# Will this change to a Trainium2 kernel pass its check?

The kernel runs 4 model parts in a row (deberta, fastc, griffin, zamba) on the 8 cores of one Trainium2 chip. It is written with Tile and Bass and kept as a source tree under src/, which a build step joins into one file. The check builds it, runs it in the instruction-level simulator with the race detector on, and compares the outputs with a reference. The source before the change passes.

## The change

~~~diff
--- a/src/deberta/qkv.py
+++ b/src/deberta/qkv.py
@@ -33,32 +33,36 @@
     f = slice(384 * half, 384 * half + 384)
     dst = ws.view(FIRST + load, C, D)[:, :, f]
     k.nc.sync.dma_start(out=dst, in_=src[:, f].rearrange("(c p) n -> p c n", p=128)).then_inc(k.got[8 + 2 * load + half], 16)
-def keys_queries(k, n, ws, done):
+def keys(k, n, ws, done):
     p, a, v, g = n
-    nc, b8 = k.nc, k["stat"][:, 56:62]
+    nc = k.nc
     nc.tensor.wait_ge(k.dve, v)
     for half in range(2):
-        m, at = slice(3 * half, 3 * half + 3), 3 * half
         half_ready(k, WK, half)
         ps = by_feature(k, ws.view(FIRST + WK, C, D), half, EDGE, OWN, half)
         if half == 0:
             turn_vectors(k, p + 1)
             nc.vector.wait_ge(k.dve, v + 1)
-            nc.vector.tensor_scalar(out=b8, in0=k["cols0"][:, 6:12], scalar1=0.125, scalar2=None, op0=ALU.mult).then_inc(k.dve, 1)
-        bias = k["cols0"][:, m].unsqueeze(2).to_broadcast([128, 3, OWN])
-        nc.vector.wait_ge(k.pe, p + 1 + at)
+        bias = k["cols0"][:, 3 * half : 3 * half + 3].unsqueeze(2).to_broadcast([128, 3, OWN])
+        nc.vector.wait_ge(k.pe, p + 1 + 2 * half)
         nc.vector.tensor_tensor(out=k[f"keys_own{half}"][:], in0=ps, in1=bias, op=ALU.add).then_inc(k.dve, 1)
-        done[(k.dve, v + 3 + 3 * half)] = [k[f"keys_own{half}"][:]]
+        done[(k.dve, v + 2 + half)] = [k[f"keys_own{half}"][:]]
+    return p + 3, a, v + 3, g
+def queries(k, n, ws):
+    p, a, v, g = n
+    nc, b8 = k.nc, k["stat"][:, 56:62]
+    nc.vector.tensor_scalar(out=b8, in0=k["cols0"][:, 6:12], scalar1=0.125, scalar2=None, op0=ALU.mult).then_inc(k.dve, 1)
+    nc.vector.wait_ge(k.dve, v + 1)
+    for half in range(2):
         half_ready(k, WQ, half)
         ps = by_feature(k, ws.view(FIRST + WQ, C, D), half, 0, T, 4 + half)
-        bias = b8[:, m].unsqueeze(2).to_broadcast([128, 3, T])
-        nc.vector.wait_ge(k.pe, p + 3 + 2 * half)
-        nc.vector.wait_ge(k.dve, v + 2)
+        bias = b8[:, 3 * half : 3 * half + 3].unsqueeze(2).to_broadcast([128, 3, T])
+        nc.vector.wait_ge(k.pe, p + 1 + half)
         for odd in range(2):
             rows, first = slice(64 * odd, 64 * odd + 64), 6 * half + odd
             out = k["qz"][rows, first : first + 5 : 2, :]
             nc.vector.scalar_tensor_tensor(out=out, in0=ps[rows, :, ::-1], scalar=0.125, in1=bias[rows], op0=ALU.mult, op1=ALU.add).then_inc(k.dve, 1)
-    return p + 5, a, v + 8, g
+    return p + 2, a, v + 5, g
 def values(k, n, ws, done):
     p, a, v, g = n
     nc, w = k.nc, ws.view(FIRST + WV, C, D)
--- a/src/deberta/sections.py
+++ b/src/deberta/sections.py
@@ -11,22 +11,24 @@
     nc, loads = k.nc, plan.loads(k.ins)
     with section(k, "d_keys") as done:
         w = [k.ins["deberta_w_" + name] for name in "kqv"]
-        for half in range(2):
-            for i in range(2):
+        for i in (0, 2):
+            for half in range(2):
                 qkv.load(k, ws, i, half, w[i])
         k.pid_act, k.pid_sp = nc.scalar.partition_id(), nc.sync.partition_id()
         load.load_rows(k, done)
-        qkv.load(k, ws, 2, 0, w[2])
-        nc.sync.wait_ge(k.pe, 5)
+        nc.sync.wait_ge(k.pe, 4)
+        for half in range(2):
+            qkv.load(k, ws, 1, half, w[1])
         load.load_bias(k, 0)
         done[(k.got[4], 48)] = [k["pos0"][:]]
-        qkv.load(k, ws, 2, 1, w[2])
         f_load.load_small(k, done)
         n = build_consts(k)
         n = qkv.turn_x(k, n)
-        n = qkv.keys_queries(k, n, ws, done)
+        n = qkv.keys(k, n, ws, done)
         n = qkv.values(k, n, ws, done)
+        n = qkv.queries(k, n, ws)
         close(k, done, n, "ident twice rev ones ones32 half cols0 stat x16 xT qz vrows vrows2 w0 w1 w2 banks0 banks1 banks2 banks3")
+    k.cc.wait_entry_barrier(synchronizes=[k["keys0"][:]])
     for half in range(2):
         gather(k, k[f"keys{half}"][:], k[f"keys_own{half}"][:], "R p m t -> S p R m t")
     for half in range(2):
~~~

## Review

Nothing has been printed yet except the change itself, which reorders the weight loads and splits keys_queries into keys and queries. This read of src/deberta/qkv.py is to show how half_ready, by_feature, load, turn_vectors and values use semaphores and banks in the source before the change.

~~~text
$ cat -n src/deberta/qkv.py | sed -n '1,80p'
1	from concourse import mybir
2	from src.deberta.config import C, D, EDGE, FIRST, OWN, T, WK, WQ, WV
3	ALU = mybir.AluOpType
4	VECTORS = 54
5	def turn_x(k, n):
6	    p, a, v, g = n
7	    nc, ps = k.nc, k.bank16(7)[:, 0 : C * T]
8	    nc.tensor.wait_ge(k.pool, g)
9	    nc.tensor.wait_ge(k.got[0], 48)
10	    for c in range(C):
11	        mm = nc.tensor.transpose(ps[:, c * T : c * T + T], k["x16"][0:T, c * 128 : c * 128 + 128], k["ident"][0:T, 0:T])
12	    mm.then_inc(k.pe, 1)
13	    nc.vector.wait_ge(k.pe, p + 1)
14	    nc.vector.tensor_copy(out=k["xT"][:], in_=ps.rearrange("p (c t) -> p c t", t=T)).then_inc(k.dve, 1)
15	    return p + 1, a, v + 1, g
16	def turn_vectors(k, p):
17	    nc, cols = k.nc, k.bank16(6)[:, 0:VECTORS]
18	    nc.tensor.wait_ge(k.got[1], 96)
19	    nc.tensor.transpose(cols, k["vrows"][0:VECTORS, :], k["ident"][0:VECTORS, 0:VECTORS]).then_inc(k.pe, 1)
20	    nc.vector.wait_ge(k.pe, p + 1)
21	    nc.vector.tensor_copy(out=k["cols0"][:, 0:VECTORS], in_=cols).then_inc(k.dve, 1)
22	def by_feature(k, w, half, lo, n, bank):
23	    ps = k.bank(bank)[:, 0 : 3 * n].rearrange("p (m t) -> p m t", t=n)
24	    for m in range(3):
25	        for c in range(C):
26	            f = (3 * half + m) * 128
27	            mm = k.nc.tensor.matmul(ps[:, m, :], lhsT=w[:, c, f : f + 128], rhs=k["xT"][:, c, lo : lo + n], start=c == 0, stop=c == C - 1)
28	    mm.then_inc(k.pe, 1)
29	    return ps
30	def half_ready(k, load, half):
31	    k.nc.tensor.wait_ge(k.got[8 + 2 * load + half], 16)
32	def load(k, ws, load, half, src):
33	    f = slice(384 * half, 384 * half + 384)
34	    dst = ws.view(FIRST + load, C, D)[:, :, f]
35	    k.nc.sync.dma_start(out=dst, in_=src[:, f].rearrange("(c p) n -> p c n", p=128)).then_inc(k.got[8 + 2 * load + half], 16)
36	def keys_queries(k, n, ws, done):
37	    p, a, v, g = n
38	    nc, b8 = k.nc, k["stat"][:, 56:62]
39	    nc.tensor.wait_ge(k.dve, v)
40	    for half in range(2):
41	        m, at = slice(3 * half, 3 * half + 3), 3 * half
42	        half_ready(k, WK, half)
43	        ps = by_feature(k, ws.view(FIRST + WK, C, D), half, EDGE, OWN, half)
44	        if half == 0:
45	            turn_vectors(k, p + 1)
46	            nc.vector.wait_ge(k.dve, v + 1)
47	            nc.vector.tensor_scalar(out=b8, in0=k["cols0"][:, 6:12], scalar1=0.125, scalar2=None, op0=ALU.mult).then_inc(k.dve, 1)
48	        bias = k["cols0"][:, m].unsqueeze(2).to_broadcast([128, 3, OWN])
49	        nc.vector.wait_ge(k.pe, p + 1 + at)
50	        nc.vector.tensor_tensor(out=k[f"keys_own{half}"][:], in0=ps, in1=bias, op=ALU.add).then_inc(k.dve, 1)
51	        done[(k.dve, v + 3 + 3 * half)] = [k[f"keys_own{half}"][:]]
52	        half_ready(k, WQ, half)
53	        ps = by_feature(k, ws.view(FIRST + WQ, C, D), half, 0, T, 4 + half)
54	        bias = b8[:, m].unsqueeze(2).to_broadcast([128, 3, T])
55	        nc.vector.wait_ge(k.pe, p + 3 + 2 * half)
56	        nc.vector.wait_ge(k.dve, v + 2)
57	        for odd in range(2):
58	            rows, first = slice(64 * odd, 64 * odd + 64), 6 * half + odd
59	            out = k["qz"][rows, first : first + 5 : 2, :]
60	            nc.vector.scalar_tensor_tensor(out=out, in0=ps[rows, :, ::-1], scalar=0.125, in1=bias[rows], op0=ALU.mult, op1=ALU.add).then_inc(k.dve, 1)
61	    return p + 5, a, v + 8, g
62	def values(k, n, ws, done):
63	    p, a, v, g = n
64	    nc, w = k.nc, ws.view(FIRST + WV, C, D)
65	    for half in range(2):
66	        f, ps = slice(384 * half, 384 * half + 384), k.bank(2 + half)[0:OWN, 0:384]
67	        half_ready(k, WV, half)
68	        for c in range(C):
69	            mm = nc.tensor.matmul(ps, lhsT=k["xT"][:, c, EDGE : EDGE + OWN], rhs=w[:, c, f], start=c == 0, stop=c == C - 1)
70	        mm.then_inc(k.pe, 1)
71	        nc.scalar.wait_ge(k.pe, p + 1 + half)
72	        nc.scalar.copy(out=k[f"values_own{half}"][0:OWN, :], in_=ps).then_inc(k.act, 1)
73	        done[(k.act, a + 1 + half)] = [k[f"values_own{half}"][:]]
74	    return p + 2, a + 2, v, g
~~~

The lines showed k.pe as turn_x 1, then per-half increments, and that the k.pe waits of queries in the change count one per by_feature call, while the second k.pe wait of keys also counts the step of turn_vectors. This read of src/deberta/sections.py is to show the section order, the close call, the gathers and whatever stands before and after d_keys.

~~~text
$ cat -n src/deberta/sections.py | sed -n '1,80p'
1	from src.common.consts import build_consts
2	from src.common.exchange import gather, signal
3	from src.common.section import close, section
4	from src.common.vectors import load_rows
5	from src.deberta import attention, ffn, load, plan, qkv
6	from src.fastc import load as f_load
7	from src.fastc import plan as f_plan
8	from src.griffin import load as g_load
9	from src.zamba import load as z_load
10	def run(k, ws):
11	    nc, loads = k.nc, plan.loads(k.ins)
12	    with section(k, "d_keys") as done:
13	        w = [k.ins["deberta_w_" + name] for name in "kqv"]
14	        for half in range(2):
15	            for i in range(2):
16	                qkv.load(k, ws, i, half, w[i])
17	        k.pid_act, k.pid_sp = nc.scalar.partition_id(), nc.sync.partition_id()
18	        load.load_rows(k, done)
19	        qkv.load(k, ws, 2, 0, w[2])
20	        nc.sync.wait_ge(k.pe, 5)
21	        load.load_bias(k, 0)
22	        done[(k.got[4], 48)] = [k["pos0"][:]]
23	        qkv.load(k, ws, 2, 1, w[2])
24	        f_load.load_small(k, done)
25	        n = build_consts(k)
26	        n = qkv.turn_x(k, n)
27	        n = qkv.keys_queries(k, n, ws, done)
28	        n = qkv.values(k, n, ws, done)
29	        close(k, done, n, "ident twice rev ones ones32 half cols0 stat x16 xT qz vrows vrows2 w0 w1 w2 banks0 banks1 banks2 banks3")
30	    for half in range(2):
31	        gather(k, k[f"keys{half}"][:], k[f"keys_own{half}"][:], "R p m t -> S p R m t")
32	    for half in range(2):
33	        gather(k, k[f"values{half}"][:], k[f"values_own{half}"][0:96, :], "R (c i) f -> S (R i) c f", c=6)
34	    with section(k, "d_main") as done:
35	        nc.sync.wait_ge(k.scored, 1)
36	        for j in range(1, 4):
37	            load.load_bias(k, j)
38	        for i in range(3, 12):
39	            ws.load(i, loads[i], done)
40	        n = attention.attend(k, (0, 0, 0, 0))
41	        n = ffn.project(k, n, ws)
42	        f_plan.load_behind_deberta(k, ws, done, n)
43	        load_rows(k, k["vrows2"], g_load.rows(k) + z_load.rows(k), k.got[3])
44	        z_load.load_small(k, k.got[3])
45	        done[(k.got[3], 16 * 27)] = [k[name][:] for name in ("vrows2", "z_wdt", "z_heads")]
46	        n = ffn.normed(k, n)
47	        n = f_load.turn_small(k, n)
48	        n = ffn.ffn(k, n, ws)
49	        close(k, done, n, plan.MAIN + " " + f_plan.PREPARED + " ident rev ones half cols0 stat banks0 banks1 banks2 banks3")
50	    return signal(k, [k[name] for name in "pos0 pos1 pos2 pos3 row_bo row_bdown row_gm row_bm".split()])
~~~

The section lines call load_rows and load_bias of src/deberta/load.py around the wait for k.pe. On which queues do they run, and which semaphores do they raise?

~~~text
$ cat -n src/deberta/load.py | sed -n '1,50p'
1	from concourse import bass
2	from src.common.vectors import by128
3	from src.deberta.config import EDGE, OWN, T
4	from src.deberta.plan import columns
5	ROWS = (("row_bo", "b_o"), ("row_bdown", "b_down"), ("row_gm", "g_m"), ("row_bm", "b_m"))
6	def windows(pid):
7	    return (EDGE, OWN, pid * OWN), (0, EDGE, (pid * OWN + 764) % 768), (EDGE + OWN, EDGE, (pid * OWN + OWN) % 768)
8	def load_rows(k, done):
9	    nc, x = k.nc, k.ins["deberta_x"]
10	    for row, n, first in windows(k.pid_act):
11	        nc.scalar.dma_start(out=k["x16"][row : row + n, :], in_=x[bass.ds(first, n), :]).then_inc(k.got[0], 16)
12	    for at, vector in columns(k.ins).values():
13	        src = by128(vector[:])
14	        nc.scalar.dma_start(out=k["vrows"][at : at + src.shape[0], :], in_=src).then_inc(k.got[1], 16)
15	    for name, src in ROWS:
16	        nc.scalar.dma_start(out=k[name][:], in_=k.ins["deberta_" + src].rearrange("(o f) -> o f", o=1)).then_inc(k.got[3], 16)
17	    done[(k.got[3], 16 * len(ROWS))] = [k[name][:] for name, _ in ROWS]
18	def load_bias(k, j):
19	    nc, flat = k.nc, k.ins["deberta_pos_bias"]
20	    for row, n, first in windows(k.pid_sp):
21	        at = flat[3 * j : 3 * j + 3, bass.ds(768 - n - first, 768)]
22	        src = bass.AP(tensor=at.tensor, offset=at.offset, ap=[[1, n], [1535, 3], [1, 768]])
23	        nc.sync.dma_start(out=k[f"pos{j}"][T - row - n : T - row, :, :], in_=src).then_inc(k.got[4 + j], 16)
~~~

The lines of qkv.py showed the k.pe and k.dve counts but no line on the collective entry barrier that the change adds. Where in the library source is wait_entry_barrier defined or called?

~~~text
$ grep -rnE entry_barrier lib/concourse
(library or docs, not printed)
~~~

Section lines 30 to 33 place the gathers right after d_keys closes. The library search pointed to lib/concourse/tile.py lines 938 to 1416. What does wait_entry_barrier at 1200 do, and does it refuse or synchronize anything?

~~~text
$ cat -n lib/concourse/tile.py | sed -n '1176,1255p'
(library or docs, not printed)
~~~

The same library search pointed to line 1416 of lib/concourse/tile.py for the once-only helper. When does it return a wait, and on which engine or queue is that wait placed?

~~~text
$ cat -n lib/concourse/tile.py | sed -n '1405,1475p'
(library or docs, not printed)
~~~

Tile.py lines 1200 to 1209 place a barrier wait on the Pool queue where no earlier operation of the collective in the current basic block took it, and 1416 to 1429 then give none to the collective's later operations in that block. For the counts, sections.py line 1 imports build_consts from src/common/consts.py. Which engines write qz, stat and cols0 there, and what counts does it return?

~~~text
$ cat -n src/common/consts.py | sed -n '1,60p'
1	from concourse import mybir
2	from src.common.arena import BF, CONST, F32
3	def place_consts(k):
4	    end = k.place_all(
5	        CONST,
6	        [
7	            ("ident", (128, 128), BF),
8	            ("twice", (128, 128), BF),
9	            ("rev", (128, 104), BF),
10	            ("ones", (128, 128), BF),
11	            ("ones32", (128, 128), F32),
12	            ("half", (128, 8), F32),
13	            ("cols0", (128, 128), F32),
14	            ("cols1", (128, 128), F32),
15	            ("cols2", (128, 128), F32),
16	            ("edge", (128, 2), F32),
17	        ],
18	    )
19	    assert end <= CONST + 4096, end
20	def build_consts(k):
21	    nc, ident = k.nc, k["ident"][:]
22	    nc.gpsimd.memset(ident, 0.0).then_inc(k.pool, 1)
23	    nc.gpsimd.wait_ge(k.pool, 1)
24	    nc.gpsimd.affine_select(out=ident, in_=ident, pattern=[[-1, 128]], compare_op=mybir.AluOpType.not_equal, fill=1.0, base=0, channel_multiplier=1).then_inc(k.pool, 1)
25	    for name, value in (("ones", 1.0), ("ones32", 1.0), ("half", -0.5)):
26	        nc.vector.memset(k[name][:], value).then_inc(k.dve, 1)
27	    for name in ("vrows2", "qz"):
28	        nc.vector.memset(k[name][:], 0.0).then_inc(k.dve, 1)
29	    nc.vector.wait_ge(k.pool, 2)
30	    nc.vector.tensor_copy(out=k["rev"][0:104, :], in_=k["ident"][0:104, 0:104][:, ::-1]).then_inc(k.dve, 1)
31	    nc.vector.tensor_scalar(out=k["twice"][:], in0=ident, scalar1=2.0, scalar2=None, op0=mybir.AluOpType.mult).then_inc(k.dve, 1)
32	    return 0, 0, 7, 2
~~~

build_consts returns dve 7, pool 2, pe 0, with qz zeroed by the vector engine. Semaphore and slot definitions are not shown yet. Which lines of src define k.got, k.pe, k.dve, k.scored, k.place and the ring, and which lines call run for each model?

~~~text
$ grep -rnE 'got|scored|RING|SLOTS?\b|def place|def bank|landing|\.run\(|semaphore' src
src/main.py:11:        schedule.run(tc, ins, outs, stack)
src/griffin/plan.py:3:def place(k):
src/deberta/sections.py:22:        done[(k.got[4], 48)] = [k["pos0"][:]]
src/deberta/sections.py:35:        nc.sync.wait_ge(k.scored, 1)
src/deberta/sections.py:43:        load_rows(k, k["vrows2"], g_load.rows(k) + z_load.rows(k), k.got[3])
src/deberta/sections.py:44:        z_load.load_small(k, k.got[3])
src/deberta/sections.py:45:        done[(k.got[3], 16 * 27)] = [k[name][:] for name in ("vrows2", "z_wdt", "z_heads")]
src/deberta/plan.py:3:def place(k):
src/deberta/attention.py:15:            k.nc.vector.wait_ge(k.got[4 + h // 3], 48)
src/deberta/load.py:11:        nc.scalar.dma_start(out=k["x16"][row : row + n, :], in_=x[bass.ds(first, n), :]).then_inc(k.got[0], 16)
src/deberta/load.py:14:        nc.scalar.dma_start(out=k["vrows"][at : at + src.shape[0], :], in_=src).then_inc(k.got[1], 16)
src/deberta/load.py:16:        nc.scalar.dma_start(out=k[name][:], in_=k.ins["deberta_" + src].rearrange("(o f) -> o f", o=1)).then_inc(k.got[3], 16)
src/deberta/load.py:17:    done[(k.got[3], 16 * len(ROWS))] = [k[name][:] for name, _ in ROWS]
src/deberta/load.py:23:        nc.sync.dma_start(out=k[f"pos{j}"][T - row - n : T - row, :, :], in_=src).then_inc(k.got[4 + j], 16)
src/deberta/qkv.py:9:    nc.tensor.wait_ge(k.got[0], 48)
src/deberta/qkv.py:18:    nc.tensor.wait_ge(k.got[1], 96)
src/deberta/qkv.py:31:    k.nc.tensor.wait_ge(k.got[8 + 2 * load + half], 16)
src/deberta/qkv.py:35:    k.nc.sync.dma_start(out=dst, in_=src[:, f].rearrange("(c p) n -> p c n", p=128)).then_inc(k.got[8 + 2 * load + half], 16)
src/schedule.py:27:        f_sections.run(k, ws, d_sections.run(k, ws))
src/schedule.py:28:        z_sections.run(k, ws, g_sections.run(k, ws))
src/common/outputs.py:2:def place_outputs(k):
src/common/arena.py:5:SLOT = 9216
src/common/arena.py:6:SLOTS = 12
src/common/arena.py:7:RING = 0
src/common/arena.py:8:CONST = RING + SLOT * SLOTS
src/common/arena.py:21:        self.pe, self.act, self.dve, self.pool = (tc.alloc_semaphore("count_" + n) for n in ("pe", "act", "dve", "pool"))
src/common/arena.py:22:        for name in ("scored", "topped", "exped", "turned", "copied0", "copied1", "mixed", "upped", "acted"):
src/common/arena.py:23:            setattr(self, name, tc.alloc_semaphore(name))
src/common/arena.py:24:        self.got = [tc.alloc_semaphore(f"got{i}") for i in range(14)]
src/common/arena.py:25:    def place(self, name, shape, dtype, offset):
src/common/arena.py:33:    def place_all(self, start, table):
src/common/arena.py:43:    def bank(self, i):
src/common/arena.py:45:    def bank16(self, i):
src/common/stream.py:1:from src.common.arena import BF, RING, SLOT, SLOTS
src/common/stream.py:5:        self.sem = [k.tc.alloc_semaphore(f"weights{i}") for i in range(SLOTS)]
src/common/stream.py:6:        self.slots = [k.place(f"w{i}", (128, SLOT // 2), BF, RING + SLOT * i) for i in range(SLOTS)]
src/common/stream.py:8:        return self.slots[i % SLOTS][:, 0 : chunks * width].rearrange("p (c n) -> p c n", n=width)
src/common/stream.py:10:        nc, sem, slot, count = self.k.nc, self.sem[i % SLOTS], self.slots[i % SLOTS], before
src/common/consts.py:3:def place_consts(k):
src/common/exchange.py:5:def open_exchange(k, landing):
(54 lines in all)
~~~

stream.py places twelve slots, and arena.py lines 5 and 6 give 9216 bytes times 12. The semaphore lines point to src/schedule.py lines 27 and 28 for the order of the models. What precedes d_keys, which landing tiles open the exchange, and is run inside that block?

~~~text
$ cat -n src/schedule.py | sed -n '1,50p'
1	from src.common import exchange
2	from src.common.arena import Kit
3	from src.common.consts import place_consts
4	from src.common.outputs import place_outputs
5	from src.common.stream import Stream
6	from src.deberta import plan as d_plan
7	from src.deberta import sections as d_sections
8	from src.fastc import plan as f_plan
9	from src.fastc import sections as f_sections
10	from src.griffin import plan as g_plan
11	from src.griffin import sections as g_sections
12	from src.zamba import plan as z_plan
13	from src.zamba import sections as z_sections
14	LANDING = ["keys0", "keys1", "values0", "values1", "f_keys0", "f_keys1", "f_values0", "f_values1", "g_h", "g_x1", *(f"g_{x}{t}{i}" for x in "us" for t in "ab" for i in range(2)), "g_x20", "g_x21", "g_ss80", "g_ss81"]
15	LANDING += [*(f"g_hid{t}{m}" for t in range(2) for m in range(3)), "z_x", *(f"z_v{h}" for h in range(4)), "z_ss"]
16	def run(tc, ins, outs, stack):
17	    k = Kit(tc, ins, outs, stack)
18	    place_consts(k)
19	    ws = Stream(k)
20	    d_plan.place(k)
21	    f_plan.place(k)
22	    g_plan.place(k)
23	    z_plan.place(k)
24	    place_outputs(k)
25	    stack.enter_context(tc.manual_schedule())
26	    with exchange.open_exchange(k, [k[n] for n in (*LANDING, *(f"y{i}all" for i in range(4)))]):
27	        f_sections.run(k, ws, d_sections.run(k, ws))
28	        z_sections.run(k, ws, g_sections.run(k, ws))
~~~

schedule.py runs under manual_schedule with keys0, keys1, values0 and values1 among the shared landings. The transfers and the explicit wait both use barrier_sem or barrier_wait in tile.py. Where are barrier_sem and barrier_wait assigned, so that the explicit wait can be compared with the wait riding on a transfer?

~~~text
$ grep -rnE 'barrier_sem\b|barrier_wait\b|class BarrierSem|remote_sem_alloc_barrier_wait:' lib/concourse/tile.py
(library or docs, not printed)
~~~

tile.py 690 types barrier_sem as MonotonicSemaphore. Where does the library define that class and its sync_wait?

~~~text
$ grep -rnE 'class MonotonicSemaphore|def sync_wait\(|synchronizes: ' lib/concourse
(library or docs, not printed)
~~~

The search for barrier_sem and barrier_wait pointed to lib/concourse/tile.py lines 2501 to 2530 for the entry barrier's signals. What do those signals synchronize and release?

~~~text
$ cat -n lib/concourse/tile.py | sed -n '2470,2549p'
(library or docs, not printed)
~~~

Tile.py 2480 to 2527 names the shared tiles for release in signals of the entry barrier and takes one semaphore, last_sem, for both wait forms. The question left for the check is whether the added wait and the new order pass together.

## Verdict

1. The change loads the keys and values weights first, the queries weights after k.pe 4, computes queries last, and puts an explicit entry-barrier wait before the first gather.
2. PE counts: turn_x 1; keys 2, vectors 3, keys 4; values 5, 6; queries 7, 8. The new waits of DVE are 2, 4, 7, 8 and of ACT 5, 6, each on its own product.
3. DVE counts: build_consts 7, turn_x 8, cols0 9, keys_own 10 and 11, b8 12, qz 16. The done entries v + 2 + half are 10 and 11; close is handed pe 8, act 2, dve 16, pool 2. cols0 is waited for at 9 and b8 at 12; DVE itself zeroes qz earlier.
4. The wait of sync for k.pe 4 needs turn_x, keys and vectors. Their x16 and vrows loads are on the scalar queue, and keys weights stand ahead on sync. No cycle appears.
5. Weights lie in separate slots (stream.py 6, arena.py 5-6) with one got semaphore per half, each waited for by PE. Banks 4 and 5 stay apart from 0 to 3, 6 and 7.
6. The risk that weighs most is the barrier wait: keys0 alone is named. tile.py 1200-1209 puts it on Pool with the same token, and entry signals release the landings. Its Rust body stays unread, so this is likely, not closed.

Forecast: passes.

## The check

~~~text
tile_stack_deberta_fastc_griffin_zamba.py: 46 modules, 1969 lines
Relative error of output 0 in the simulator: 3.781e-03
Relative error of output 1 in the simulator: 5.708e-03
Relative error of output 2 in the simulator: 8.386e-03
Relative error of output 3 in the simulator: 9.517e-03
1 passed
~~~

## What the pass rests on

The run passed with relative errors from 3.781e-03 to 9.517e-03, which leaves open which order carries the change. The vector wait for k.pe in queries guards banks 4 and 5. Does the library say when a read of unwritten PSUM raises, before or after a race report?

~~~text
$ grep -rnE uninitialized lib/concourse
(library or docs, not printed)
~~~

The earlier printing of qkv.py predates the change, while src now holds the changed kernel. Which vector waits does the changed file hold, and is the wait in queries a line of its own that occurs once?

~~~text
$ grep -rnE wait_ge src/deberta/qkv.py
8:    nc.tensor.wait_ge(k.pool, g)
9:    nc.tensor.wait_ge(k.got[0], 48)
13:    nc.vector.wait_ge(k.pe, p + 1)
18:    nc.tensor.wait_ge(k.got[1], 96)
20:    nc.vector.wait_ge(k.pe, p + 1)
31:    k.nc.tensor.wait_ge(k.got[8 + 2 * load + half], 16)
39:    nc.tensor.wait_ge(k.dve, v)
45:            nc.vector.wait_ge(k.dve, v + 1)
47:        nc.vector.wait_ge(k.pe, p + 1 + 2 * half)
55:    nc.vector.wait_ge(k.dve, v + 1)
60:        nc.vector.wait_ge(k.pe, p + 1 + half)
75:        nc.scalar.wait_ge(k.pe, p + 1 + half)
~~~

The changed qkv.py holds the wait once, at line 60 for nc.vector, and the library search showed a check_uninitialized_reads option but not its order against the race detector. Does the check fail when queries no longer waits for its own matmuls, and which message comes first?

Line 60 makes DVE wait for k.pe 7 and 8, the counts of the two queries products. The change moved queries behind values, so this wait counts the step of turn_x, the three steps of keys (two products and the vectors) and the two values steps first. Without it, DVE passes keys at k.pe 4 and the b8 step at k.dve 12, then reads banks 4 and 5 while PE is likely still at the values or waiting for the queries weights, which sync loads only after k.pe 4. Those bank bytes are then likely unwritten, or written by a matmul that nothing orders.

~~~diff
--- a/src/deberta/qkv.py
+++ b/src/deberta/qkv.py
@@ -57,7 +57,6 @@
         half_ready(k, WQ, half)
         ps = by_feature(k, ws.view(FIRST + WQ, C, D), half, 0, T, 4 + half)
         bias = b8[:, 3 * half : 3 * half + 3].unsqueeze(2).to_broadcast([128, 3, T])
-        nc.vector.wait_ge(k.pe, p + 1 + half)
         for odd in range(2):
             rows, first = slice(64 * odd, 64 * odd + 64), 6 * half + odd
             out = k["qz"][rows, first : first + 5 : 2, :]
~~~

The check should fail at the first qz instruction of half 0: likely an uninitialized read of banks2 by DVE, before PE has written bank 4; a race report between the same two is the other possibility.

~~~text
tile_stack_deberta_fastc_griffin_zamba.py: 46 modules, 1968 lines
E   concourse.bass_interp.WorkerFailure: Worker process crashed during simulation: 1 (exit code 1), 2 (exit code 1), 3 (exit code 1), 4 (exit code 1), 5 (exit code 1), 6 (exit code 1), 7 (exit code 1), 8 (exit code 1)
E   Worker 1 raised RuntimeError: Attempt to read data for psum tensor banks2 (id: 3) accessed memory that's uninitialized [len(self.mem_ids) = 4]
E   caused by RuntimeError: in instruction I-465: OpDebugInfo(OpDebugInfoData { op_name: None, tensorizer_id: None, filename: Some("tile_stack_deberta_fastc_griffin_zamba.py"), lineno: Some(718), bass_funcname: Some("deberta_qkv__queries"), kernel_name: Some("test_tile_stack_deberta_fastc_griffin_zamba:timed_kernel"), 
E   (The other workers' errors are in this exception's `raised`, and on stderr.)
1 failed
~~~

## Why

Queries now follows values on PE, and the returned counts follow that order: turn_x takes k.pe to 1, keys with the vectors to 4, values to 6, and queries to 8. DVE therefore waits for 7 and 8 before reading banks 4 and 5 into qz. The changed kernel passed. With that wait deleted, worker 1 stopped in queries on an uninitialized read of PSUM tensor banks2. The runs do not isolate the k.pe 4 wait on the sync queue, the b8 wait or the added entry-barrier wait.

In the source before the change and in the version that passed, each half's DVE read of the query product followed a k.pe wait whose count included that product; deleting the wait from the latter failed.

Read before the verdict: src/deberta/qkv.py:1-80, src/deberta/sections.py:1-80, src/deberta/load.py:1-50, lib/concourse/tile.py:1176-1255, lib/concourse/tile.py:1405-1475, src/common/consts.py:1-60, src/schedule.py:1-50, lib/concourse/tile.py:2470-2549.
